# Will this change to a Trainium2 kernel pass its check?

The kernel runs 3 model parts in a row (pythia1b, helium, granmoe) on the 8 cores of one Trainium2 chip. It is written with Tile and Bass and kept as a source tree under src/, which a build step joins into one file. The check builds it, runs it in the instruction-level simulator with the race detector on, and compares the outputs with a reference. The source before the change passes.

## The change

~~~diff
--- a/src/pythia1b/norm.py
+++ b/src/pythia1b/norm.py
@@ -50,10 +50,13 @@
     halves = [scale_on_dve(k, 2, h, m) for h in range(2)]
     warm.fill(k, s, 44)
     for i, marks, readers in ((0, scaled[:1] * 2, (act, act)), (1, scaled[1:] * 2, (dve, dve)), (2, halves, (dve, act))):
+        if i == 2:
+            for vectors in k.vectors:
+                vectors.turn(s)
         for h in range(2):
             turn(k, s, i, h, marks[h], readers[h])
         if i != 1:
-            warm.fill(k, s, (12, 0, 16)[i])
+            warm.fill(k, s, (12, 0, 10)[i])
     s.frees(halves[1], p.stats, p.mv)
     s.frees(scaled[1], p.mv)
 
--- a/src/pythia1b/project.py
+++ b/src/pythia1b/project.py
@@ -32,13 +32,7 @@
 def emit(k):
     p = k.py
     with Section(k) as s:
-        there = k.vectors[0].turn(s)
-        wait(k.nc.vector, there)
-        wait(k.nc.scalar, there)
         ready = [affine(k, p.ha, "pythia1b_g_a", "pythia1b_b_a", c, k.nc.scalar if c % 3 == 2 else k.nc.vector) for c in range(K)]
-        there = k.vectors[1].turn(s)
-        wait(k.nc.vector, there)
-        wait(k.nc.scalar, there)
         for c in range(K):
             hm = affine(k, p.hm, "pythia1b_g_m", "pythia1b_b_m", c)
         _, k0 = side(k, s, "k", 0, ready)
~~~

## Review

The diff moves the turn calls on k.vectors from project.py into norm.py, drops four waits, and lowers a warm fill from 16 to 10. Starting from the names in the diff: where is k.vectors built, where is turn defined, and which other lines call turn or use the vectors?

~~~text
$ grep -rnE 'vectors|def turn|\.turn\(|Vectors' src
src/schedule.py:36:        k.stream.batch(s, k.small[0], k.vectors[0].loads(), k.nc.scalar)
src/schedule.py:37:        small = k.vectors[1].loads() + load.angles(k) + granmoe_load.angles(k)
src/schedule.py:54:        mix.turn(k, s, LATE)
src/schedule.py:58:        mix.turn(k, s, EARLY)
src/schedule.py:84:        rows.turn(k, s, p.own[LATE], p.rows[LATE], (0, 1))
src/schedule.py:130:        rows.turn(k, s, he.own, he.rows, (0, 1), folded)
src/schedule.py:134:        new, marks = granmoe_project.turn(k, s, there)
src/schedule.py:142:        rows.turn(k, s, p.own[EARLY], p.rows[EARLY], (0,), folded)
src/schedule.py:144:        there = granmoe_mix.turn(k, s, there)
src/schedule.py:151:        rows.turn(k, s, p.own[EARLY], p.rows[EARLY], (1,), folded)
src/common/setup.py:3:from src.common.vectors import FIRST, SECOND, Vectors
src/common/setup.py:11:    k.vectors = [Vectors(k, 1024, FIRST, "a"), Vectors(k, 2304, SECOND, "b")]
src/common/setup.py:21:    v = k.vectors[0] if name in k.vectors[0].first else k.vectors[1]
src/common/setup.py:25:    v = k.vectors[0] if name in k.vectors[0].first else k.vectors[1]
src/common/rows.py:4:def turn(k, s, own, rows, which, *marks):
src/common/vectors.py:6:class Vectors:
src/common/vectors.py:23:    def turn(self, s):
src/pythia1b/mix.py:5:def turn(k, s, half):
src/pythia1b/norm.py:23:def turn(k, s, i, h, m, reader):
src/pythia1b/project.py:35:        there = k.vectors[0].turn(s)
src/pythia1b/project.py:39:        there = k.vectors[1].turn(s)
src/pythia1b/project.py:48:        turned_k = rotary.turn(k, s, p.k, k0)
src/pythia1b/project.py:51:        turned_q = rotary.turn(k, s, p.q, q0)
src/pythia1b/rotary.py:5:def turn(k, s, t, there):
src/granmoe/mix.py:6:def turn(k, s, there):
src/granmoe/project.py:16:def turn(k, s, there):
~~~

The grep showed Vectors built at setup.py:11 with the arguments 1024 and 2304, turn defined at vectors.py:23, and its two callers at project.py:35 and 39; loads() is called at schedule.py:36-37. Following the turn call of the diff: what does turn read, write, wait for and free, and on which engines?

~~~text
$ cat -n src/common/vectors.py | sed -n '1,60p'
1	from src.common import evacuate, transpose
2	from src.common.names import BF, F32, P
3	FIRST = [("pythia1b_g_a", 16), ("pythia1b_b_a", 16), ("pythia1b_g_m", 16), ("pythia1b_b_m", 16)]
4	SECOND = [("pythia1b_b_q", 2), ("pythia1b_b_k", 2), ("pythia1b_b_v", 2), ("pythia1b_b_up", 8), ("pythia1b_b_o", 2),
5	          ("pythia1b_b_down", 2), ("helium_g_m", 16), ("granmoe_g_a", 8)]
6	class Vectors:
7	    def __init__(self, k, at, names, set_name):
8	        place = k.arena.place
9	        self.k, self.names = k, names
10	        self.count = sum(n for _, n in names)
11	        self.quad = names is FIRST
12	        shape = [self.count // 4, 4 * P] if self.quad else [self.count, P]
13	        self.rows = place("part" if self.quad else "const", 0 if self.quad else at, "rows_" + set_name, shape, BF, (0, 1))
14	        self.cols = place("const", at + 256, "cols_" + set_name, [P, self.count], F32, (0, 11))
15	        self.first, row = {}, 0
16	        for name, n in names:
17	            self.first[name] = row
18	            row += n
19	    def loads(self):
20	        f = 4 if self.quad else 1
21	        rows = lambda name, n: self.rows[self.first[name] // f:(self.first[name] + n) // f, :]
22	        return [(self.rows, rows(name, n), self.k.ins[name][:].rearrange("(k p) -> k p", p=f * P)) for name, n in self.names]
23	    def turn(self, s):
24	        k, n = self.k, self.count
25	        bank = k.banks.next(s)
26	        if self.quad:
27	            r = n // 4
28	            done = transpose.into(k, bank, [(bank.b[:, r * b:r * (b + 1)], self.rows[:, b:4 * P:4]) for b in range(4)], r)
29	            out, in_ = self.cols[:].rearrange("p (r b) -> p b r", b=4), bank.b[:, 0:n].rearrange("p (b r) -> p b r", b=4)
30	        else:
31	            done = transpose.into(k, bank, [(bank.b[:, 0:n], self.rows[:])], n)
32	            out, in_ = self.cols[:], bank.b[:, 0:n]
33	        there = evacuate.copy(k, k.nc.vector, bank, done, out, in_)
34	        s.frees(done, self.rows)
35	        s.frees(there, self.cols)
36	        return there
~~~

Lines 13-14 answer it: rows_a lies in "part" at 0 with span (0, 1), and lines 25-35 take a bank, transpose, copy on nc.vector and free rows and cols. Following the norm.py hunk: what stands before and after the moved turns, and in which Section?

~~~text
$ cat -n src/pythia1b/norm.py | sed -n '1,66p'
1	from src.common import evacuate, transpose, warm
2	from src.common.names import ACT, ALU, P
3	from src.common.order import wait
4	def chunk(k, i, c):
5	    wait(k.nc.vector, k.mark["x", i])
6	    k.mark["stats"] = k.dve.up(k.nc.vector.bn_stats(out=k.py.stats[:, i, c, :], in_=k.py.x[i][:, 512 * c:512 * c + 512]))
7	def root(k, i):
8	    nc, p = k.nc, k.py
9	    m = k.dve.up(nc.vector.bn_aggr(out=p.mv[:, i, 0:2], in_=p.stats[:, i]), after=k.mark["stats"])
10	    wait(nc.scalar, m)
11	    return k.act.up(nc.scalar.activation(out=p.mv[:, i, 2:3], in_=p.mv[:, i, 1:2], func=ACT.Sqrt, bias=k.use(k.eps)[:, 1:2], scale=1.0))
12	def factors(k, i, m):
13	    nc, p = k.nc, k.py
14	    wait(nc.vector, m)
15	    m = k.dve.up(nc.vector.reciprocal(out=p.mv[:, i, 3:4], in_=p.mv[:, i, 2:3]))
16	    if i == 2:
17	        return m
18	    return k.dve.up(nc.vector.scalar_tensor_tensor(out=p.mv[:, i, 4:5], in0=p.mv[:, i, 0:1], scalar=-1.0, in1=p.mv[:, i, 3:4], op0=ALU.mult, op1=ALU.mult), after=m)
19	def scale_on_act(k, i, m):
20	    nc, p = k.nc, k.py
21	    wait(nc.scalar, m)
22	    return k.act.up(nc.scalar.activation(out=p.x[i][:], in_=p.x[i][:], func=ACT.Identity, bias=p.mv[:, i, 4:5], scale=p.mv[:, i, 3:4]))
23	def turn(k, s, i, h, m, reader):
24	    nc, p = k.nc, k.py
25	    bank = k.banks.next(s)
26	    first = lambda c: 512 * (2 * h + c // 4) + c % 4
27	    pairs = [(bank.b[:, c * P:(c + 1) * P], p.x[i][:, first(c):first(c) + 509:4]) for c in range(8)]
28	    done = transpose.into(k, bank, pairs, P, m)
29	    evacuate.copy(k, reader, bank, done, p.xt[:, 8 * h:8 * h + 8, i * P:(i + 1) * P], bank.b.rearrange("p (c t) -> p c t", c=8))
30	    s.frees(bank.free, p.xt)
31	    s.frees(done, p.x[i])
32	def scale_on_dve(k, i, h, m):
33	    nc, p = k.nc, k.py
34	    half = p.x[i][:, 1024 * h:1024 * h + 1024]
35	    return k.dve.up(nc.vector.tensor_scalar(out=half, in0=half, scalar1=p.mv[:, i, 0:1], scalar2=p.mv[:, i, 3:4], op0=ALU.subtract, op1=ALU.mult), after=m)
36	def emit(k, s):
37	    nc, p = k.nc, k.py
38	    act, dve = nc.scalar, nc.vector
39	    scaled = []
40	    for c in range(4):
41	        chunk(k, 0, c)
42	    m = root(k, 0)
43	    for i in (1, 2):
44	        chunk(k, i, 0)
45	        scaled.append(scale_on_act(k, i - 1, factors(k, i - 1, m)))
46	        for c in range(1, 4):
47	            chunk(k, i, c)
48	        m = root(k, i)
49	    m = factors(k, 2, m)
50	    halves = [scale_on_dve(k, 2, h, m) for h in range(2)]
51	    warm.fill(k, s, 44)
52	    for i, marks, readers in ((0, scaled[:1] * 2, (act, act)), (1, scaled[1:] * 2, (dve, dve)), (2, halves, (dve, act))):
53	        for h in range(2):
54	            turn(k, s, i, h, marks[h], readers[h])
55	        if i != 1:
56	            warm.fill(k, s, (12, 0, 16)[i])
57	    s.frees(halves[1], p.stats, p.mv)
58	    s.frees(scaled[1], p.mv)
~~~

Lines 52-58 show the turns would stand between tile 1 and tile 2 of x, with no load wait beside them in norm.py. Open hazards: rows read before their load, bank reuse, a lifetime for rows or cols, the dropped DVE and ACT waits. Following schedule.py:36-37 from the first grep: who loads and waits for rows, and where is norm.emit placed?

~~~text
$ cat -n src/schedule.py | sed -n '1,80p'
1	from src.common import rows, setup, warm
2	from src.common.exchange import Exchange
3	from src.common.kernel import Kernel
4	from src.common.names import ACT, ENG
5	from src.common.order import Section, wait
6	from src.granmoe import keys, load as granmoe_load, mix as granmoe_mix, norm as granmoe_norm, output, project as granmoe_project
7	from src.granmoe import rotation, scores as granmoe_scores
8	from src.granmoe.plan import Plan as GranmoePlan
9	from src.helium import down as helium_down, fold as helium_fold, gate, load as helium_load, norm as helium_norm
10	from src.helium.plan import Plan as HeliumPlan
11	from src.pythia1b import down, fold, load, mix, norm, project, scores, tables, up
12	from src.pythia1b.config import EARLY, LATE
13	from src.pythia1b.plan import Plan as PythiaPlan
14	EVEN, ODD = range(0, 16, 2), range(1, 16, 2)
15	def run(tc, ins, outs):
16	    k = Kernel(tc, ins, outs)
17	    setup.place(k)
18	    k.py, k.he, k.gr = PythiaPlan(k), HeliumPlan(k), GranmoePlan(k)
19	    targets = [*k.py.recv[LATE], *k.py.recv[EARLY], *k.py.y, k.he.last_recv, k.he.recv, k.gr.recv, k.he.rows, k.py.rows[EARLY]]
20	    with tc.manual_schedule():
21	        k.nc.gpsimd.memset(k.gr.recv[:], 0.0)
22	        k.x = Exchange(k, [t[:] for t in targets] + [k.py.late_rows[:, :, :, :]], 16)
23	        first_rows(k)
24	        attention_and_late_rows(k)
25	        late_exchange(k)
26	        helium(k)
27	        granmoe(k)
28	        ends(k)
29	        k.x.close()
30	    k.arena.close()
31	def first_rows(k):
32	    weights = load.weights(k)
33	    setup.early(k)
34	    with Section(k) as s:
35	        load.rows(k, s)
36	        k.stream.batch(s, k.small[0], k.vectors[0].loads(), k.nc.scalar)
37	        small = k.vectors[1].loads() + load.angles(k) + granmoe_load.angles(k)
38	        k.stream.batch(s, k.small[1], small[:4], k.nc.sync)
39	        k.stream.run(s, weights[:4])
40	        k.stream.batch(s, k.small[1], small[4:], k.nc.sync)
41	        s.frees((k.small[1], k.small[1].n), *(t for t, _, _ in small))
42	        k.stream.run(s, weights[4:])
43	        k.nc.scalar.preload_act_table(ACT.Sqrt)
44	        norm.emit(k, s)
45	    load.residual(k)
46	    project.emit(k)
47	    rotation.emit(k)
48	def attention_and_late_rows(k):
49	    p = k.py
50	    with Section(k) as s:
51	        k.stream.run(s, helium_load.gate_up(k, 0))
52	        scores.emit(k, s)
53	        up.tiles(k, s, LATE, (0, 1, 2))
54	        mix.turn(k, s, LATE)
55	        up.tiles(k, s, LATE, (3,))
56	        mix.values(k, s, LATE)
57	        up.tiles(k, s, LATE, (4,))
58	        mix.turn(k, s, EARLY)
59	        up.tiles(k, s, LATE, (5,))
60	        mix.values(k, s, EARLY)
61	        up.tiles(k, s, LATE, (6, 7))
62	        s.frees(k.mark["scores"], p.q, p.k)
63	    with Section(k) as s:
64	        tables.residual(k, s)
65	    for j, which in enumerate((EVEN, ODD)):
66	        with Section(k) as s:
67	            down.tiles(k, s, LATE, which)
68	        k.x.scatter_parts(p.recv[LATE][j][:], p.part[LATE][j][:])
69	def late_exchange(k):
70	    p = k.py
71	    with Section(k) as s:
72	        up.tiles(k, s, EARLY, (0, 1, 2))
73	        fold.tile(k, s, LATE, 0)
74	    k.x.gather_tiles(p.y[0][:], p.own[LATE][0][:])
75	    with Section(k) as s:
76	        up.tiles(k, s, EARLY, (3,))
77	        fold.tile(k, s, LATE, 1)
78	    k.x.gather_tiles(p.y[1][:], p.own[LATE][1][:])
79	    with Section(k) as s:
80	        up.tiles(k, s, EARLY, (4, 5))
~~~

Lines 34-44 answer it: norm.emit runs in the same Section as the batches of k.vectors[0] and [1], while project.emit at line 46 follows it, and no explicit wait on k.small stands here. Following the Section and wait imports at line 5: what do Section, frees and wait do at entry and exit?

~~~text
$ cat -n src/common/order.py | sed -n '1,60p'
1	class Count:
2	    def __init__(self, tc, name):
3	        self.name, self.sem = name, tc.alloc_semaphore(name)
4	        self.n = 0
5	        self.entry = 0
6	        self.seen = {}
7	    def up(self, inst, after=None, by=1):
8	        if after is not None and after[1] > after[0].entry:
9	            inst.wait_op(after[0].sem, after[1] - after[0].entry, "sem-ge")
10	        inst.then_inc(self.sem, by)
11	        self.n += by
12	        return self, self.n
13	def wait(engine, *marks):
14	    for mark in marks:
15	        if mark is None:
16	            continue
17	        count, value = mark
18	        if value > count.entry and value > count.seen.get(engine, 0):
19	            engine.wait_ge(count.sem, value - count.entry)
20	            count.seen[engine] = value
21	class Section:
22	    def __init__(self, k):
23	        self.k, self.done, self.last, self.constants = k, {}, {}, {}
24	    def __enter__(self):
25	        for count in self.k.counts:
26	            count.entry = count.n
27	            count.seen = {}
28	        self.guard = self.k.tc.tile_critical(done=self.done)
29	        self.guard.__enter__()
30	        self.banks = {}
31	        self.k.section = self
32	        return self
33	    def frees(self, mark, *tensors):
34	        count, value = mark
35	        assert value > count.entry, "a mark from before this section"
36	        for t in tensors:
37	            before = self.last.get((t.name, count.name))
38	            self.last[t.name, count.name] = (count, max(value, before[1] if before else 0), t)
39	    def __exit__(self, *exc):
40	        if exc[0] is None:
41	            for bank in self.banks.values():
42	                if bank.free is not None and bank.free[1] > bank.free[0].entry:
43	                    self.frees(bank.free, bank.tensor)
44	            for count, value, t in self.last.values():
45	                self.done.setdefault((count.sem, value - count.entry), []).append(t[:])
46	            for count in self.k.counts:
47	                if count.n > count.entry:
48	                    self.done.setdefault((count.sem, count.n - count.entry), [])
49	            if self.done:
50	                self.done[next(iter(self.done))].extend(t[:] for t in self.constants.values())
51	            self.k.section = None
52	        return self.guard.__exit__(*exc)
~~~

The schedule lines put both batches and norm.emit in one Section, and the rows reach the chip through k.stream.batch at lines 36, 38 and 40. Following those calls: does batch or run leave any wait for the tensor engine, and on which semaphore does each load count up?

~~~text
$ cat -n src/common/stream.py | sed -n '1,60p'
1	from src.common.order import Count, wait
2	LANES = 8
3	class Stream:
4	    def __init__(self, k):
5	        self.nc = k.nc
6	        self.lanes = [Count(k.tc, f"lane{i}") for i in range(LANES)]
7	        self.last = [None] * LANES
8	        self.turn = 0
9	    def load(self, s, tensor, dst, src, queue=None):
10	        i = self.turn % LANES
11	        self.turn += 1
12	        queue = queue or self.nc.sync
13	        wait(queue, self.last[i])
14	        self.last[i] = self.lanes[i].up(queue.dma_start(out=dst, in_=src), by=16)
15	        s.frees(self.last[i], tensor)
16	        return self.last[i]
17	    def batch(self, s, count, loads, queue):
18	        for _, dst, src in loads:
19	            mark = count.up(queue.dma_start(out=dst, in_=src), by=16)
20	        s.frees(mark, *(tensor for tensor, _, _ in loads))
21	        return mark
22	    def run(self, s, loads):
23	        for tensor, dst, src in loads:
24	            self.load(s, tensor, dst, src)
~~~

order.py lines 33-51 show frees and exit record completion marks, and stream.py lines 17-21 show batch counts on the given count with no wait on an engine. So batch itself leaves the load of rows unguarded. Following vectors.py:28: what does transpose.into wait for when no mark is passed?

~~~text
$ cat -n src/common/transpose.py | sed -n '1,40p'
1	from src.common.order import wait
2	def into(k, bank, pairs, rows, *marks):
3	    nc = k.nc
4	    wait(nc.tensor, bank.free, *marks)
5	    for out, in_ in pairs:
6	        inst = nc.tensor.transpose(out, in_, k.use(k.ident)[0:rows, 0:rows])
7	    return k.pe.up(inst)
~~~

Line 4 of transpose.py waits on bank.free and on marks that turn does not pass, so the PE has no explicit load wait. An indirect order is left to examine, through k.mark["x", i]. Following k.small and k.mark from schedule.py:36-41 and norm.py:5: where are these counts raised, waited on and loaded in all of src/?

~~~text
$ grep -rnE 'small|mark\["x"|def rows|\.batch\(|def residual|def weights' src
src/schedule.py:36:        k.stream.batch(s, k.small[0], k.vectors[0].loads(), k.nc.scalar)
src/schedule.py:37:        small = k.vectors[1].loads() + load.angles(k) + granmoe_load.angles(k)
src/schedule.py:38:        k.stream.batch(s, k.small[1], small[:4], k.nc.sync)
src/schedule.py:40:        k.stream.batch(s, k.small[1], small[4:], k.nc.sync)
src/schedule.py:41:        s.frees((k.small[1], k.small[1].n), *(t for t, _, _ in small))
src/common/arena.py:6:    "small": 12288,
src/common/softmax.py:3:def rows(k, bank, ready, scores, out, stat, scale=1.0):
src/common/kernel.py:13:        self.small = [Count(tc, f"small{i}") for i in range(5)]
src/common/kernel.py:14:        self.counts = [self.pe, self.act, self.dve, self.pool, *self.small, *self.stream.lanes]
src/pythia1b/norm.py:5:    wait(k.nc.vector, k.mark["x", i])
src/pythia1b/tables.py:14:def residual(k, s):
src/pythia1b/plan.py:37:        self.own = [[a("small", 6144 + 768 * (1 - h) + 384 * j, f"own{h}{j}", [P, HALF], BF, (5, 11)) for j in range(2)] for h in range(2)]
src/pythia1b/plan.py:38:        self.rows = [a("early", 49152, "rows0", [Q, 2, 8, 256], BF, (10, 11)), a("small", 8448, "rows1", [Q, 2, 1, 256], BF, (6, 11))]
src/pythia1b/load.py:4:def rows(k, s):
src/pythia1b/load.py:7:        k.mark["x", i] = k.stream.batch(s, k.small[2 + i], [(p.x[i], p.x[i][:], x[i * P:(i + 1) * P, :])], k.nc.scalar)
src/pythia1b/load.py:11:def residual(k):
src/pythia1b/load.py:14:def weights(k):
src/granmoe/norm.py:6:def rows(k, s):
src/granmoe/plan.py:29:        self.recv = a("small", 3072, "g_recv", [P, 8, 192], BF, (0, 11))
src/helium/plan.py:14:        self.acc = a("small", 9472, "h_acc", [P, 2, ROWS], F32, (8, 8))
src/helium/plan.py:15:        self.sums = a("small", 11008, "h_sums", [P, ROWS], BF, (8, 8))
src/helium/plan.py:21:        self.last = a("small", 11520, "last_part", [P, 8, 24], BF, (9, 10))
src/helium/plan.py:22:        self.last_recv = a("small", 0, "last_recv", [P, 8, 8, 24], BF, (0, 10))
src/helium/plan.py:23:        self.own = [a("small", 7680 + 384 * j, f"h_own{j}", [P, ROWS], BF, (10, 11)) for j in range(2)]
~~~

In all of src/, small[0] and small[1] are named at schedule.py:36-41 and no wait names them there; load.py:7 puts each x[i] on small[2 + i] with the k.nc.scalar queue. Following load.py:7: which loads stand before the vectors on that queue?

~~~text
$ cat -n src/pythia1b/load.py | sed -n '1,40p'
1	from concourse import bass
2	from src.common.names import P
3	from src.pythia1b.config import K
4	def rows(k, s):
5	    p, x = k.py, k.ins["pythia1b_x"]
6	    for i in range(3):
7	        k.mark["x", i] = k.stream.batch(s, k.small[2 + i], [(p.x[i], p.x[i][:], x[i * P:(i + 1) * P, :])], k.nc.scalar)
8	def angles(k):
9	    names = zip(k.py.angles, ("pythia1b_cos", "pythia1b_sin"))
10	    return [(t, t[:, :, 32 * h:32 * h + 32], k.ins[name][:, :].rearrange("(t p) n -> p t n", p=P)) for t, name in names for h in range(2)]
11	def residual(k):
12	    src = k.ins["pythia1b_x"][:, bass.ds(k.nc.gpsimd.partition_id() * 256, 256)]
13	    k.nc.gpsimd.dma_start(out=k.py.xc[:], in_=src.rearrange("(t p) n -> p t n", p=P))
14	def weights(k):
15	    p = k.py
16	    w = lambda n: k.ins["pythia1b_" + n]
17	    tiles = lambda ap: ap.rearrange("(k p) n -> p k n", p=P)
18	    quads = lambda ap: ap.rearrange("(p b) n -> p b n", b=4)
19	    loads = []
20	    for t, n in ((p.w_k, "w_k"), (p.w_q, "w_q"), (p.w_v, "w_v")):
21	        loads += [(t, t[:, c:c + 4, :], quads(w(n)[P * c:P * (c + 4), :])) for c in range(0, K, 4)]
22	    loads += [(t, t[:], quads(w("w_up")[512 * i:512 * i + 512, :])) for i, t in enumerate(p.w_up)]
23	    loads += [(p.w_o, p.w_o[:], tiles(w("w_o")[:, :]))]
24	    loads += [(t, t[:], tiles(w("w_down")[256 * i:256 * i + 256, :])) for i, t in enumerate(p.w_down)]
25	    return loads
~~~

Lines 6-7 put the three x loads on k.nc.scalar ahead of the loads of k.vectors[0], on small[2] to small[4], so an x mark says nothing of a later load of vectors. Following the frees and tile_critical of order.py: does Tile add a wait inside a critical section, and how does the simulator treat an unordered DMA write and read?

~~~text
$ grep -rnE 'tile_critical|race detect|data race|uninitiali[sz]ed|unwritten' docs
(library or docs, not printed)
~~~

Line 118 of docs/trainium-docs/programming-models/02-tile.md states that a critical body gets no waits from Tile between its own instructions; line 140 opens an example with done=. Following line 140 of that page: what does done= promise to a later section, and does it reach a reader in the same section?

~~~text
$ cat -n docs/trainium-docs/programming-models/02-tile.md | sed -n '116,175p'
(library or docs, not printed)
~~~

That page says that, with done=, later code which depends on what the body does with a listed tile is held until the tile's value is reached, while the order among the instructions of one body is left to the kernel's waits and drains; rows are loaded and read in one body here. The bank taken at vectors.py:25 is also open. In src/common, which lines set bank.free, choose the next bank and copy out of it?

~~~text
$ grep -rnE 'class Bank|def next|\.free\b|k\.banks|tensor_copy|def copy|def fill|\.up\(|wait\(|return' src/common
src/common/evacuate.py:3:def copy(k, engine, bank, ready, out, in_):
src/common/evacuate.py:4:    wait(engine, ready)
src/common/evacuate.py:6:        bank.free = k.act.up(engine.copy(out=out, in_=in_))
src/common/evacuate.py:8:        bank.free = k.dve.up(engine.tensor_copy(out=out, in_=in_))
src/common/evacuate.py:9:    return bank.free
src/common/evacuate.py:11:    wait(engine, ready)
src/common/evacuate.py:13:        bank.free = k.act.up(engine.activation(out=out, in_=in_, func=ACT.Identity, bias=column, scale=1.0))
src/common/evacuate.py:15:        bank.free = k.dve.up(engine.tensor_scalar_add(out, in_, column))
src/common/evacuate.py:16:    return bank.free
src/common/evacuate.py:19:    wait(nc.vector, ready)
src/common/evacuate.py:24:    bank.free = k.dve.up(inst)
src/common/evacuate.py:25:    return bank.free
src/common/evacuate.py:27:    wait(k.nc.vector, ready)
src/common/evacuate.py:28:    bank.free = k.dve.up(k.nc.vector.tensor_scalar(out=out, in0=in_, scalar1=column, scalar2=factor, op0=ALU.add, op1=ALU.mult))
src/common/evacuate.py:29:    return bank.free
src/common/transpose.py:4:    wait(nc.tensor, bank.free, *marks)
src/common/transpose.py:7:    return k.pe.up(inst)
src/common/warm.py:3:def fill(k, s, n):
src/common/warm.py:4:    bank = k.banks.next(s)
src/common/warm.py:6:    wait(k.nc.tensor, bank.free)
src/common/warm.py:9:    bank.free = k.pe.up(inst)
src/common/arena.py:38:        return self.nc.alloc_sbuf_tensor_at(name, shape, dtype, offset=self.base + lo)
src/common/banks.py:2:class Bank:
src/common/banks.py:7:        self.free = None
src/common/banks.py:8:class Banks:
src/common/banks.py:12:    def next(self, section):
src/common/banks.py:16:        return bank
src/common/banks.py:20:        return bank
src/common/stream.py:13:        wait(queue, self.last[i])
src/common/stream.py:14:        self.last[i] = self.lanes[i].up(queue.dma_start(out=dst, in_=src), by=16)
src/common/stream.py:16:        return self.last[i]
src/common/stream.py:19:            mark = count.up(queue.dma_start(out=dst, in_=src), by=16)
src/common/stream.py:21:        return mark
src/common/order.py:12:        return self, self.n
src/common/order.py:13:def wait(engine, *marks):
src/common/order.py:32:        return self
src/common/order.py:42:                if bank.free is not None and bank.free[1] > bank.free[0].entry:
src/common/order.py:43:                    self.frees(bank.free, bank.tensor)
src/common/order.py:52:        return self.guard.__exit__(*exc)
src/common/setup.py:23:    return k.use(v.cols)[:, at:at + 1]
(65 lines in all)
~~~

The grep showed evacuate.py lines 4-9 waiting on ready and setting bank.free, and transpose.py line 4 waiting on bank.free, which closes bank reuse for turn as far as banks.next hands out one of these banks; its lines 12-20 were not read. The load order stays without a guard. What does the check report for the changed kernel?

## Verdict

1. The change moves both turns from the Section of project.py into norm.emit, called at schedule.py:44 inside the Section that starts the loads of rows_a and rows_b at lines 36-40.
2. Before: s.frees marked the rows (stream.py:20, schedule.py:41), and order.py:44-45 listed them in done=. Tile then made the transposes of the later Section wait for small[0] and small[1].
3. Now: load and transpose share one critical body, where Tile adds no waits between the body's own instructions. turn passes no mark (vectors.py:28, 31), so transpose.py:4 waits for bank.free alone. The grep of src/ shows no other line naming small[0] or small[1] besides schedule.py:36-41.
4. Indirect order: the PE is behind the scaled marks of tiles 0 and 1, which come through the x marks. Those count small[2] to small[4] (load.py:7), whose DMAs precede those of rows_a on the scalar queue; they prove no completion of the vectors.
5. Dropped DVE and ACT waits: s.frees(there, self.cols) at vectors.py:35 puts cols into done=, so Tile orders affine in the later Section. Closed.
6. Banks: evacuate.py:4-9 and transpose.py:4 guard reuse; banks.next was not read, so rotation stays open with small weight, as does the sharing of bytes by rows_a.
7. The DMA writes and PE reads of the rows are unordered. The race detector likely reports it: data race.

Forecast: data race.

## The check

~~~text
tile_stack_pythia1b_helium_granmoe.py: 49 modules, 1346 lines
E   concourse.bass_interp.WorkerRaceCondition: Worker process crashed during simulation: 1 (exit code 1), 2 (exit code 1), 3 (exit code 1), 4 (exit code 1), 5 (exit code 1), 6 (exit code 1), 7 (exit code 1), 8 (exit code 1)
E   Worker 1 raised bass_rust.RaceCondition: Single-core race (core 0)
E   READ(timed_kernel/rows_a_99) without proper synchronization with prior op WRITE(timed_kernel/rows_a_99) that updates small0 to 16, but this READ only waited on small0 >= 0. The prior op is SDMA packets on HWDGE queue of Activation (qActDynamicHW) engines 0,1,2,3 (#3 on engine 0).
E   Prior Instruction I-264 : ACT DMACopy out=[dt.bfloat16@timed_kernel/rows_a_99_set:[[512, 4], [1, 512]]] in=[dt.bfloat16@pythia1b_g_a_set:[[512, 4], [1, 512]]] queue=qActDynamicHW mode=Copy oob_is_err=True cce_op=AluOpType.bypass single_packet=False ant_dge_precooked=True  update:S[small0]+=16 layer=timed_kernel
E   Current Instruction I-453 :  PE Matmult out=[dt.bfloat16@bank6_set:[[1024, 128], [1, 16]]] in=[dt.bfloat16@timed_kernel/ident_94_set:[[128, 16], [1, 16]], dt.bfloat16@timed_kernel/rows_a_99_set:[[512, 16], [4, 128]]] start_tensor_calc=True stop_tensor_calc=True is_transpose=True tile_size=(32, 128) tile_position=(0, 0)  layer=timed_kernel
E   Prior WRITE AP: PhysicalAccessPattern(ap=[[512, 4], [1, 512]], offset=0, dtype=dt.bfloat16, dynamic_ap_info=None, memref='timed_kernel/rows_a_99', memsetref='timed_kernel/rows_a_99_set', shape_register=None, bass_ap=None)
E   Current READ AP: PhysicalAccessPattern(ap=[[512, 16], [4, 128]], offset=0, dtype=dt.bfloat16, dynamic_ap_info=None, memref='timed_kernel/rows_a_99', memsetref='timed_kernel/rows_a_99_set', shape_register=None, bass_ap=None)
E   Shadow view of prior WRITE:27
E   Shadow view of current READ:176
E   Prior Instruction Traceback:
E     File "test_sim_stack_pythia1b_helium_granmoe.py", line 1161, in test_tile_stack_pythia1b_helium_granmoe
E       _rtest()
E     File "test_sim_stack_pythia1b_helium_granmoe.py", line 867, in test_tile_stack_pythia1b_helium_granmoe
E       _ret = tile_stack_pythia1b_helium_granmoe_kernel(tc, ins, outs)
E     File "src/main.py:15, in tile_stack_pythia1b_helium_granmoe_kernel
E       schedule__run(tc, ins, outs)
E     File "src/schedule.py:23, in schedule__run
E       schedule__first_rows(k)
E     File "src/schedule.py:36, in schedule__first_rows
E       k.stream.batch(s, k.small[0], k.vectors[0].loads(), k.nc.scalar)
E     File "src/common/stream.py:19, in batch
E       mark = count.up(queue.dma_start(out=dst, in_=src), by=16)
E   Current Instruction Traceback:
E     File "test_sim_stack_pythia1b_helium_granmoe.py", line 1161, in test_tile_stack_pythia1b_helium_granmoe
E       _rtest()
E     File "test_sim_stack_pythia1b_helium_granmoe.py", line 867, in test_tile_stack_pythia1b_helium_granmoe
E       _ret = tile_stack_pythia1b_helium_granmoe_kernel(tc, ins, outs)
E     File "src/main.py:15, in tile_stack_pythia1b_helium_granmoe_kernel
E       schedule__run(tc, ins, outs)
E     File "src/schedule.py:23, in schedule__run
E       schedule__first_rows(k)
E     File "src/schedule.py:44, in schedule__first_rows
E       pythia1b_norm__emit(k, s)
E     File "src/pythia1b/norm.py:55, in pythia1b_norm__emit
E       vectors.turn(s)
E     File "src/common/vectors.py:28, in turn
E       done = common_transpose__into(k, bank, [(bank.b[:, r * b:r * (b + 1)], self.rows[:, b:4 * common_names__P:4]) for b in range(4)], r)
E     File "src/common/transpose.py:6, in common_transpose__into
E       inst = nc.tensor.transpose(out, in_, k.use(k.ident)[0:rows, 0:rows])
E   caused by RuntimeError: in instruction I-453: OpDebugInfo(OpDebugInfoData { op_name: None, tensorizer_id: None, filename: Some("tile_stack_pythia1b_helium_granmoe.py"), lineno: Some(225), bass_funcname: Some("common_transpose__into"), kernel_name: Some("test_tile_stack_pythia1b_helium_granmoe:timed_kernel"), 
E   (The other workers' errors are in this exception's `raised`, and on stderr.)
1 failed
~~~

## Finding the cause

The output names the PE read of rows_a through vectors.py:28, from norm.py:55, against the batch DMA of schedule.py:36, with small0 waited on to 0. The dropped waits lie in project.py. What does project.emit do with cols now, on which engines, and does any of it need an order beyond the Section edge?

~~~text
$ cat -n src/pythia1b/project.py | sed -n '1,60p'
1	from src.common import evacuate, matmul
2	from src.common.names import ACT, ALU, P
3	from src.common.order import Section, wait
4	from src.pythia1b import rotary, tables
5	from src.pythia1b.config import K, ROWS, SCALE
6	def affine(k, out, gain, bias, c, engine=None):
7	    nc, p = k.nc, k.py
8	    if engine is nc.scalar:
9	        return k.act.up(engine.activation(out=out[:, c, :], in_=p.xt[:, c, :], func=ACT.Identity, bias=k.col(bias, c), scale=k.col(gain, c)))
10	    return k.dve.up(nc.vector.tensor_scalar(out=out[:, c, :], in0=p.xt[:, c, :], scalar1=k.col(gain, c), scalar2=k.col(bias, c), op0=ALU.mult, op1=ALU.add))
11	def side(k, s, name, m, marks=None):
12	    nc, p = k.nc, k.py
13	    w, out = (p.w_k, p.k) if name == "k" else (p.w_q, p.q)
14	    bank = k.banks.next(s)
15	    wait(nc.tensor, bank.free)
16	    for c in range(K):
17	        wait(nc.tensor, marks and marks[c])
18	        inst = nc.tensor.matmul(bank.f[:, 0:ROWS], lhsT=w[:, c, m * P:(m + 1) * P], rhs=p.ha[:, c, :], start=c == 0, stop=c == K - 1)
19	    done = k.pe.up(inst)
20	    column = k.col("pythia1b_b_" + name, m)
21	    if name == "k":
22	        evacuate.add_column(k, nc.scalar, bank, done, out[:, m, :], bank.f[:, 0:ROWS], column)
23	    else:
24	        evacuate.add_then_scale(k, bank, done, out[:, m, :], bank.f[:, 0:ROWS], column, SCALE)
25	    return done, bank.free
26	def values(k, s, i):
27	    nc, p = k.nc, k.py
28	    bank = k.banks.next(s)
29	    pairs = [(p.ha[:, c, i * P:(i + 1) * P], p.w_v[:, c, :]) for c in range(K)]
30	    done = matmul.group(k, bank, bank.f[:, 0:256], pairs)
31	    return done, evacuate.copy(k, nc.scalar, bank, done, p.v[:, i, :], bank.f[:, 0:256])
32	def emit(k):
33	    p = k.py
34	    with Section(k) as s:
35	        ready = [affine(k, p.ha, "pythia1b_g_a", "pythia1b_b_a", c, k.nc.scalar if c % 3 == 2 else k.nc.vector) for c in range(K)]
36	        for c in range(K):
37	            hm = affine(k, p.hm, "pythia1b_g_m", "pythia1b_b_m", c)
38	        _, k0 = side(k, s, "k", 0, ready)
39	        done_k, k1 = side(k, s, "k", 1)
40	        wait(k.nc.vector, tables.angles(k, s))
41	        _, q0 = side(k, s, "q", 0)
42	        turned_k = rotary.turn(k, s, p.k, k0)
43	        done_q, q1 = side(k, s, "q", 1)
44	        values(k, s, 0)
45	        turned_q = rotary.turn(k, s, p.q, q0)
46	        values(k, s, 1)
47	        done, there = values(k, s, 2)
48	        s.frees(hm, p.xt, p.hm)
49	        s.frees(ready[14], p.xt)
50	        s.frees(done, p.ha, p.w_v)
51	        s.frees(done_k, p.w_k)
52	        s.frees(done_q, p.w_q)
53	        s.frees(k1, p.k)
54	        s.frees(turned_k, p.k)
55	        s.frees(turned_q, p.q, p.cos, p.sin, p.turn)
56	        s.frees(q1, p.q)
57	        s.frees(there, p.v)
58	        s.frees(done, k.swap)
~~~

Lines 9-10 read cols through k.col on ACT and DVE in a later Section than the turns, so the edge must order them. Following k.col and setup.py:21-25 of the first grep: how does col reach cols, and is ident, the other operand of the transposes, prepared in an earlier Section?

~~~text
$ cat -n src/common/setup.py | sed -n '1,50p'
1	from src.common import constants
2	from src.common.names import BF, F32, P
3	from src.common.vectors import FIRST, SECOND, Vectors
4	def place(k):
5	    place = k.arena.place
6	    k.ident = place("const", 0, "ident", [P, P], BF, (0, 11))
7	    k.ones = place("const", 256, "ones", [P, P], BF, (0, 11))
8	    k.mask = place("const", 512, "mask", [96, 192], BF, (0, 3))
9	    k.swap = place("const", 896, "swap", [64, 64], BF, (0, 2))
10	    k.eps = place("const", 2272, "eps", [P, 2], F32, (0, 11))
11	    k.vectors = [Vectors(k, 1024, FIRST, "a"), Vectors(k, 2304, SECOND, "b")]
12	def early(k):
13	    nc = k.nc
14	    constants.identity(nc, k.ident[:])
15	    nc.vector.memset(k.eps[:, 0:1], 1e-6)
16	    nc.vector.memset(k.eps[:, 1:2], 1e-5)
17	    nc.vector.memset(k.ones[:], 1.0)
18	    constants.swap_matrix(nc, k.swap[:], 32)
19	    constants.causal_mask(nc, k.mask[:], 96)
20	def column(k, name, i):
21	    v = k.vectors[0] if name in k.vectors[0].first else k.vectors[1]
22	    at = v.first[name] + i
23	    return k.use(v.cols)[:, at:at + 1]
24	def columns(k, name, n):
25	    v = k.vectors[0] if name in k.vectors[0].first else k.vectors[1]
26	    return k.use(v.cols)[:, v.first[name]:v.first[name] + n]
~~~

Lines 12-19 prepare ident before the Section, and line 23 reaches cols through k.use; so no new order is needed for these as far as the Section edge holds. Bank rotation was left open. Following banks.py:12-20 of the last grep in src/common: does next hand out one of several banks with its own free mark?

~~~text
$ cat -n src/common/banks.py | sed -n '1,25p'
1	from src.common.names import BF, F32, P
2	class Bank:
3	    def __init__(self, nc, i):
4	        self.tensor = nc.alloc_psum_tensor(f"bank{i}", [P, 512], F32)
5	        self.f = self.tensor[:]
6	        self.b = self.tensor[:].bitcast(BF)
7	        self.free = None
8	class Banks:
9	    def __init__(self, nc):
10	        self.ring = [Bank(nc, i) for i in range(8)]
11	        self.turn = 0
12	    def next(self, section):
13	        bank = self.ring[self.turn % 8]
14	        self.turn += 1
15	        section.banks[bank.tensor.name] = bank
16	        return bank
17	    def plain(self):
18	        bank = self.ring[self.turn % 8]
19	        self.turn += 1
20	        return bank
~~~

Lines 10-16 of banks.py hand out a ring of eight banks, each with its own free mark, and transpose.py:4 waits on that mark, so bank reuse by the turns is closed. The missing load wait is the cause in the output. Does a PE wait on each load count, placed before each turn, let the changed kernel pass?

The message names the PE transpose at transpose.py:6, called from vectors.py:28 by norm.py:55, reading rows_a while waiting on small0 >= 0 against the scalar-queue DMA of schedule.py:36. stream.py:20 only records the mark of the batch's last load for the Section edge. In project.py the turns ran in a later Section, and Tile made them wait for the listed values. The added loop at norm.py:53-55 moved them into the Section that starts the loads, where the kernel must order its own accesses, and transpose.py:4 receives no load mark. rows_b has the same gap on small1, whose later batch is issued at schedule.py:40. The patch gives each PE turn a wait for the full value of its count; at norm.emit, both counts already include their issued batches.

~~~diff
--- a/src/pythia1b/norm.py
+++ b/src/pythia1b/norm.py
@@ -51,7 +51,8 @@
     warm.fill(k, s, 44)
     for i, marks, readers in ((0, scaled[:1] * 2, (act, act)), (1, scaled[1:] * 2, (dve, dve)), (2, halves, (dve, act))):
         if i == 2:
-            for vectors in k.vectors:
+            for count, vectors in zip(k.small, k.vectors):
+                wait(k.nc.tensor, (count, count.n))
                 vectors.turn(s)
         for h in range(2):
             turn(k, s, i, h, marks[h], readers[h])
~~~

The check likely passes: the PE waits for small0 before reading rows_a and for small1 before reading rows_b. Both loads are issued before norm.emit without depending on the PE, so the waits likely end, and the Section edge likely orders cols for project.emit.

~~~text
tile_stack_pythia1b_helium_granmoe.py: 49 modules, 1347 lines
Relative error of output 0 in the simulator: 4.121e-03
Relative error of output 1 in the simulator: 4.896e-03
Relative error of output 2 in the simulator: 4.998e-03
1 passed
~~~

## Why

The added loop in src/pythia1b/norm.py calls Vectors.turn inside the Section of src/schedule.py that starts the loads of rows_a and rows_b. By docs/trainium-docs/programming-models/02-tile.md, the order among the instructions of one tile_critical body is left to the kernel's waits and drains; turn passes no mark, so transpose.into waits on bank.free alone. The first run raised RaceCondition: the PE read rows_a, having waited only on small0 >= 0, against the DMA that raises small0. With PE waits on the full small0 and small1 counts, the check passed. The runs do not isolate rows_b: the message names rows_a, and both waits came together. Here, transposing the rows in the Section that loads them failed without PE waits on the load counts and passed with them; before the change, a later Section held.

Read before the verdict: src/common/vectors.py:1-60, src/pythia1b/norm.py:1-66, src/schedule.py:1-80, src/common/order.py:1-60, src/common/stream.py:1-60, src/common/transpose.py:1-40, src/pythia1b/load.py:1-40, docs/trainium-docs/programming-models/02-tile.md:116-175.
